# Will this change to a Trainium2 kernel pass its check?

The kernel runs 3 model parts in a row (persimmon, moonl, qwen317) on the 8 cores of one Trainium2 chip. It is written with Tile and Bass and kept as a source tree under src/, which a build step joins into one file. The check builds it, runs it in the instruction-level simulator with the race detector on, and compares the outputs with a reference. The source before the change passes.

## The change

~~~diff
--- a/src/persimmon/norm_in.py
+++ b/src/persimmon/norm_in.py
@@ -30,6 +30,7 @@
     gain, bias = (lambda k: m.norm_cols[:, 0, k : k + 1]), (lambda k: m.norm_cols[:, 1, k : k + 1])
     marks, _ = flip_rows(job, block, ROWS, BLOCKS, banks, out, gain, bias, (normed, job.tables_ready))
     job.result([out], marks)
+    return marks
 def arrange(job, half):
     m, marks = job.mem, []
     src = getattr(m, f"first{half}")
--- a/src/persimmon/opening.py
+++ b/src/persimmon/opening.py
@@ -14,7 +14,9 @@
             for half, batch in enumerate(batches):
                 plan.load_own_rows(job, half, j, batch)
         self.own = [[b.landed()] for b in batches]
-        plan.load_inputs(job)
+        plan.load_norm_columns(job)
+        job.wqkv_marks = [[], []]
+        plan.load_projections(job, 0)
         tables.load(job)
         self.rows, self.angles = Batch(job, job.act, "rows_landed"), Batch(job, job.act, "angles_landed")
         plan.load_rows(job, self.rows, self.angles)
@@ -29,7 +31,9 @@
             tables.cast(job)
             norm_in.columns(job)
         job.pe_ready = job.tables_ready
-        norm_in.flip_half(job, half, normed, m.banks[4:6] if half else m.banks[6:8])
+        flipped = norm_in.flip_half(job, half, normed, m.banks[4:6] if half else m.banks[6:8])
+        if half:
+            plan.load_projections(job, 1, flipped)
     def spread(self, vectors):
         tables.vectors(self.job, vectors)
         spread_rows(self.job, self.rows.landed(), self.angles.landed(), self.mem.banks[6:8])
--- a/src/persimmon/plan.py
+++ b/src/persimmon/plan.py
@@ -65,17 +65,17 @@
     put("room", (128, 32), F32, 210528, (0, 11))
     put("room2", (128, 32), F32, 210656, (0, 11))
     put("eps", (128, 2), F32, 210784, (0, 11))
-def load_inputs(job):
-    m, ins, load = job.mem, job.ins, job.stream.load
-    job.touch(m.wqkv, m.norm_cols16)
+def load_norm_columns(job):
+    m, ins = job.mem, job.ins
+    job.touch(m.norm_cols16)
     cols = ((j, ins[f"persimmon_{n}"].rearrange("(p k) -> p k", k=16)) for j, n in enumerate(("g_a", "b_a")))
-    job.norm_cols_marks = [load(m.norm_cols16[:, j, :], src) for j, src in cols]
-    job.wqkv_marks = [[], []]
-    for part in range(2):
-        for j, n in enumerate("qkv"):
-            w = ins[f"persimmon_w_{n}"].rearrange("(p k) c -> p k c", k=16)
-            ks = slice(8 * part, 8 * part + 8)
-            job.wqkv_marks[part].append(load(m.wqkv[:, j, ks, :], w[:, ks, :]))
+    job.norm_cols_marks = [job.stream.load(m.norm_cols16[:, j, :], src) for j, src in cols]
+def load_projections(job, part, after=()):
+    m, ks = job.mem, slice(8 * part, 8 * part + 8)
+    job.touch(m.wqkv)
+    for j, n in enumerate("qkv"):
+        w = job.ins[f"persimmon_w_{n}"].rearrange("(p k) c -> p k c", k=16)
+        job.wqkv_marks[part].append(job.stream.load(m.wqkv[:, j, ks, :], w[:, ks, :], after))
 def load_rows(job, batch, angles):
     m, ins, at = job.mem, job.ins, 0
     job.touch(m.small_rows, m.angles)
~~~

## Review

The diff splits load_inputs in src/persimmon/plan.py and issues the second half of wqkv late, after marks from flip_half. This look greps for the names in the hunks: which lines call load_inputs, touch or read wqkv, use wqkv_marks, and define job.touch and the stream's load?

~~~text
$ grep -rnE 'load_inputs|wqkv|norm_cols|def touch|def load\b|def load\(|stream\.load|\.stream =|flip_half|load_projections' src
src/qwen317/project.py:8:    job.touch(m.h3T, m.wqkv3, m.qk3, m.v3, m.turned3, m.crossed3, m.junk3, m.qkr3, m.stats3, m.turn3, m.pick, bank.pair)
src/qwen317/project.py:9:    hold(pe, job.h3_ready, bank.free, *job.wqkv3_marks)
src/qwen317/project.py:12:        last = pe.matmul(out, m.h3T[:, k, :], m.wqkv3[:, k, :], start=k == 0, stop=k == BLOCKS - 1)
src/qwen317/plan.py:13:    put("wqkv3", (128, 16, 512), BF16, 57344, (10, 11))
src/qwen317/plan.py:45:        job.kcache_marks[i] = job.stream.load(m.kcache[:, 4 * i : 4 * i + 4, :], src[:, 4 * i : 4 * i + 4], after)
src/qwen317/plan.py:50:    job.vcache_marks = [job.stream.load(m.vcache[:, 4 * i : 4 * i + 4], src[:, 4 * i : 4 * i + 4], after) for i in range(4)]
src/qwen317/plan.py:52:    m, load = job.mem, job.stream.load
src/qwen317/plan.py:53:    job.touch(m.wqkv3, m.wo3)
src/qwen317/plan.py:54:    job.wqkv3_marks = []
src/qwen317/plan.py:57:        job.wqkv3_marks.append(load(m.wqkv3[:, :, at : at + width], w, after))
src/qwen317/plan.py:61:    m, ins, load = job.mem, job.ins, job.stream.load
src/moonl/plan.py:60:def load_projections(job, after):
src/moonl/plan.py:61:    m, ins, load = job.mem, job.ins, job.stream.load
src/moonl/plan.py:86:    job.wo2_mark = job.stream.load(m.wo2[:], wo, after)
src/moonl/plan.py:88:    m, load = job.mem, job.stream.load
src/moonl/plan.py:100:    job.wdn2_marks[part] = job.stream.load(m.wdn2[:, ks, :], w[:, ks, :], after)
src/schedule.py:20:        opened = persimmon_program.opening(job, VECTORS, lambda mark: moonl_plan.load_projections(job, [mark]))
src/common/stream.py:6:    def load(self, dst, src, after=()):
src/common/stream.py:17:    def load(self, dst, src):
src/common/tables.py:9:def load(job):
src/common/job.py:14:        self.stream = Stream(self, depth=12)
src/common/job.py:30:    def touch(self, *tensors):
src/persimmon/norm_in.py:11:    job.touch(m.norm_cols16, m.norm_cols)
src/persimmon/norm_in.py:12:    hold(job.dve, *job.norm_cols_marks)
src/persimmon/norm_in.py:13:    job.norm_cols_ready = job.V.tick(job.dve.tensor_copy(m.norm_cols[:], m.norm_cols16[:]))
src/persimmon/norm_in.py:23:def flip_half(job, half, normed, banks):
src/persimmon/norm_in.py:26:    job.touch(src, m.norm_cols)
src/persimmon/norm_in.py:27:    hold(job.dve, job.norm_cols_ready)
src/persimmon/norm_in.py:28:    hold(job.act, job.norm_cols_ready)
src/persimmon/norm_in.py:30:    gain, bias = (lambda k: m.norm_cols[:, 0, k : k + 1]), (lambda k: m.norm_cols[:, 1, k : k + 1])
src/persimmon/opening.py:17:        plan.load_inputs(job)
src/persimmon/opening.py:32:        norm_in.flip_half(job, half, normed, m.banks[4:6] if half else m.banks[6:8])
src/persimmon/plan.py:20:    put("wqkv", (128, 3, 16, 256), BF16, 49152, (0, 0))
src/persimmon/plan.py:39:    put("norm_cols16", (128, 2, 16), BF16, 179968, (0, 0))
src/persimmon/plan.py:40:    put("norm_cols", (128, 2, 16), F32, 180032, (0, 0))
src/persimmon/plan.py:68:def load_inputs(job):
src/persimmon/plan.py:69:    m, ins, load = job.mem, job.ins, job.stream.load
src/persimmon/plan.py:70:    job.touch(m.wqkv, m.norm_cols16)
src/persimmon/plan.py:72:    job.norm_cols_marks = [load(m.norm_cols16[:, j, :], src) for j, src in cols]
src/persimmon/plan.py:73:    job.wqkv_marks = [[], []]
(51 lines in all)
~~~

The grep placed wqkv at 49152 in src/persimmon/plan.py line 20, load at src/common/stream.py line 6 and touch at src/common/job.py line 30; it printed no call of persimmon's load_inputs but opening.py line 17. This look reads stream.py: which semaphores and queue does load use, and how does it treat the after marks?

~~~text
$ cat -n src/common/stream.py | sed -n '1,60p'
1	from src.common.order import Mark, hold
2	class Stream:
3	    def __init__(self, job, depth):
4	        self.job, self.depth, self.count = job, depth, 0
5	        self.sems = [job.tc.alloc_semaphore(f"load{i}") for i in range(depth)]
6	    def load(self, dst, src, after=()):
7	        sp, lap, sem = self.job.sp, self.count // self.depth, self.sems[self.count % self.depth]
8	        if lap:
9	            sp.wait_ge(sem, 16 * lap)
10	        hold(sp, *after)
11	        sp.dma_start(dst, src).then_inc(sem, 16)
12	        self.count += 1
13	        return Mark(sem, 16 * lap + 16)
14	class Batch:
15	    def __init__(self, job, engine, name):
16	        self.engine, self.sem, self.count = engine, job.tc.alloc_semaphore(name), 0
17	    def load(self, dst, src):
18	        self.engine.dma_start(dst, src).then_inc(self.sem, 16)
19	        self.count += 1
20	    def landed(self):
21	        return Mark(self.sem, 16 * self.count)
~~~

The grep named src/persimmon/opening.py lines 17 and 32 as the two call sites that the diff changes. This look reads the file: in what program order do loads, flips, and later steps run, and which loads come between the old place and the new place of part 1?

~~~text
$ cat -n src/persimmon/opening.py | sed -n '1,75p'
1	from src.common import norms, tables
2	from src.common.stream import Batch
3	from src.persimmon import norm_in, plan
4	from src.persimmon.qkv import project
5	from src.persimmon.rotate import Rotation, spread_rows
6	from src.persimmon.rotate import tables as turn_tables
7	class Opening:
8	    def __init__(self, job):
9	        m = self.mem = job.mem
10	        self.job = job
11	        job.touch(m.rows0, m.rows1)
12	        batches = [Batch(job, engine, f"own_rows{half}") for half, engine in enumerate((job.sp, job.act))]
13	        for j in range(3):
14	            for half, batch in enumerate(batches):
15	                plan.load_own_rows(job, half, j, batch)
16	        self.own = [[b.landed()] for b in batches]
17	        plan.load_inputs(job)
18	        tables.load(job)
19	        self.rows, self.angles = Batch(job, job.act, "rows_landed"), Batch(job, job.act, "angles_landed")
20	        plan.load_rows(job, self.rows, self.angles)
21	        job.act.preload_act_table_set("natural_log_exp_and_others")
22	        norms.constants(job)
23	        job.v_marks, job.qkT_marks = [None] * 6, [None] * 6
24	        self.rotation, self.sets, self.full, self.flipped = Rotation(job), {}, {}, {}
25	    def norm(self, half):
26	        job, m = self.job, self.mem
27	        normed = norm_in.norm_half(job, half, self.own[half])
28	        if not half:
29	            tables.cast(job)
30	            norm_in.columns(job)
31	        job.pe_ready = job.tables_ready
32	        norm_in.flip_half(job, half, normed, m.banks[4:6] if half else m.banks[6:8])
33	    def spread(self, vectors):
34	        tables.vectors(self.job, vectors)
35	        spread_rows(self.job, self.rows.landed(), self.angles.landed(), self.mem.banks[6:8])
36	        turn_tables(self.job)
37	    def arrange(self, half):
38	        marks = norm_in.arrange(self.job, half)
39	        if half:
40	            plan.load_weights(self.job, marks[-2:])
41	        self.flipped.update(dict.fromkeys(range(3 * half, 3 * half + 3), marks))
42	    def banks(self, t):
43	        return (self.mem.banks[t], self.mem.banks[3 + t]) if t < 3 else (self.mem.banks[1], self.mem.banks[3])
44	    def all(self, t):
45	        self.full[t] = project(self.job, t, self.flipped[t], *self.banks(t))
46	    def quarter(self, t, i):
47	        self.full[t] = project(self.job, t, self.flipped[t], *self.banks(t), range(4 * i, 4 * i + 4))
48	    def begin(self, t):
49	        self.sets[t] = self.rotation.begin(t, self.full[t], *self.banks(t))
50	    def measure(self, t):
51	        self.rotation.measure(self.sets[t])
52	    def finish(self, t):
53	        self.rotation.finish(self.sets[t])
54	    def flip(self, t, bank):
55	        self.rotation.flip(t, self.sets[t], self.mem.banks[bank])
56	    def projections(self, vectors):
57	        self.arrange(0)
58	        self.all(0)
59	        self.spread(vectors)
60	        self.begin(0)
61	        self.all(1)
62	        self.arrange(1)
63	        self.measure(0)
64	        self.begin(1)
65	        self.finish(0)
66	        self.all(2)
67	        self.measure(1)
68	        self.begin(2)
69	        self.finish(1)
70	        self.flip(0, 7)
71	        tables.columns(self.job, self.mem.banks[6])
72	    def close(self):
73	        plan.load_bias_rows(self.job, [self.sets[5].summed, self.sets[5].ready])
74	        self.job.result([self.mem.hT], [self.full[5]])
~~~

The grep placed wqkv in src/persimmon/plan.py line 20 with span (0, 0). This look reads the memory plan: which other tiles overlap bytes of wqkv, with which spans, and do they live in a phase that the late load may now meet?

~~~text
$ cat -n src/persimmon/plan.py | sed -n '1,80p'
1	import concourse.bass as bass
2	from src.common import attend
3	from src.common.arena import BF16, F32
4	EIGHT = ("core_a", "core_b", "hbm")
5	SHARDS = {
6	    **{f"persimmon_w_{n}": (None, EIGHT) for n in ("q", "k", "v", "up")},
7	    **{f"persimmon_b_{n}": (EIGHT,) for n in ("q", "k", "v", "up")},
8	    **{f"persimmon_w_{n}": (EIGHT, None) for n in ("o", "down")},
9	}
10	VECTORS = [f"persimmon_{n}" for n in ("g_m", "b_m", "b_up")]
11	def place(mem):
12	    put = mem.place
13	    put("first0", (128, 8, 16, 48), BF16, 0, (0, 0))
14	    put("first1", (128, 8, 16, 48), BF16, 12288, (0, 0))
15	    put("gathered0", (128, 8, 16, 48), BF16, 24576, (1, 4))
16	    put("gathered1", (128, 8, 16, 48), BF16, 36864, (1, 4))
17	    put("hT", (128, 16, 768), BF16, 24576, (0, 0))
18	    for i in range(6):
19	        put(f"recv{i}", (128, 2048), BF16, 4096 * i, (1, 11))
20	    put("wqkv", (128, 3, 16, 256), BF16, 49152, (0, 0))
21	    put("wup", (128, 16, 1024), BF16, 73728, (0, 4))
22	    put("wdn", (128, 8, 2048), BF16, 106496, (0, 6))
23	    put("wo", (128, 2, 2048), BF16, 139264, (0, 2))
24	    put("qkT", (128, 4, 768), BF16, 147456, (1, 2))
25	    put("v", (128, 6, 256), BF16, 153600, (0, 2))
26	    put("hidT", (128, 8, 6, 128), BF16, 139264, (3, 6))
27	    for i in range(2):
28	        put(f"qk{i}", (128, 8, 64), F32, 156672 + 2048 * i, (0, 0))
29	        put(f"turned{i}", (128, 8, 64), F32, 160768 + 2048 * i, (0, 0))
30	        put(f"squares{i}", (128, 8, 64), F32, 164864 + 2048 * i, (0, 0))
31	        put(f"crossed{i}", (128, 8, 32), F32, 168960 + 1024 * i, (0, 0))
32	        put(f"qkr{i}", (128, 512), BF16, 171008 + 1024 * i, (0, 0))
33	        put(f"qk_sums{i}", (128, 16), F32, 180288 + 64 * i, (0, 1))
34	    put("turn_a", (128, 6, 2, 64), F32, 206432, (0.5, 0.5))
35	    put("turn_b", (128, 6, 2, 32), F32, 193536, (0.5, 0.5))
36	    put("angles", (128, 2, 6, 16), BF16, 177792, (0, 0))
37	    put("head_gain", (128, 2, 64), F32, 183744, (0, 0))
38	    put("small_rows", (1, 896), BF16, 184256, (0, 0))
39	    put("norm_cols16", (128, 2, 16), BF16, 179968, (0, 0))
40	    put("norm_cols", (128, 2, 16), F32, 180032, (0, 0))
41	    put("qkv_bias", (128, 768), BF16, 195072, (0.5, 0.5))
42	    put("normed0", (48, 2048), BF16, 147456, (0, 0))
43	    put("normed1", (48, 2048), BF16, 173056, (0, 0))
44	    put("table32", (128, 560), F32, 181248, (0, 0))
45	    put("vec_rows", (128, 128), BF16, 183488, (0, 0))
46	    put("res0", (48, 2048), F32, 156672, (1, 5))
47	    put("res1", (48, 2048), F32, 164864, (1, 7))
48	    for i in range(2):
49	        put(f"relu{i}", (128, 384), F32, 151552 + 1536 * i, (3, 4))
50	    attend.place(mem, "p_", 173056, (1, 2))
51	    for i in range(3):
52	        put(f"send{i}", (128, 2048), BF16, 181248 + 4096 * i, (1, 10))
53	    put("firstT0", (128, 16, 48), BF16, 193536, (0, 0))
54	    put("firstT1", (128, 16, 48), BF16, 195072, (0, 0))
55	    put("flipped0", (128, 16, 48), BF16, 193536, (1, 4))
56	    put("flipped1", (128, 16, 48), BF16, 195072, (1, 4))
57	    put("rows0", (48, 2048), BF16, 196608, (0, 11))
58	    put("rows1", (48, 2048), BF16, 200704, (0, 11))
59	    for t, at in enumerate((39936, 45056, 124160, 173056, 98304, 102400)):
60	        put(f"page{t}", (128, 2048), BF16, at, (9, 9))
61	    put("table16", (128, 560), BF16, 204800, (0, 11))
62	    put("vec_cols", (128, 128), F32, 205920, (0, 11))
63	    put("bias_rows", (33, 2048), BF16, 206432, (1, 7))
64	    put("ones", (33, 128), BF16, 211776, (0, 7))
65	    put("room", (128, 32), F32, 210528, (0, 11))
66	    put("room2", (128, 32), F32, 210656, (0, 11))
67	    put("eps", (128, 2), F32, 210784, (0, 11))
68	def load_inputs(job):
69	    m, ins, load = job.mem, job.ins, job.stream.load
70	    job.touch(m.wqkv, m.norm_cols16)
71	    cols = ((j, ins[f"persimmon_{n}"].rearrange("(p k) -> p k", k=16)) for j, n in enumerate(("g_a", "b_a")))
72	    job.norm_cols_marks = [load(m.norm_cols16[:, j, :], src) for j, src in cols]
73	    job.wqkv_marks = [[], []]
74	    for part in range(2):
75	        for j, n in enumerate("qkv"):
76	            w = ins[f"persimmon_w_{n}"].rearrange("(p k) c -> p k c", k=16)
77	            ks = slice(8 * part, 8 * part + 8)
78	            job.wqkv_marks[part].append(load(m.wqkv[:, j, ks, :], w[:, ks, :]))
79	def load_rows(job, batch, angles):
80	    m, ins, at = job.mem, job.ins, 0
~~~

stream.py holds SP on the after marks before the DMA and again on a lap of twelve semaphores; opening.py moves part 1 into norm(1); plan.py shows wqkv ends at 49152 + 3*16*256*2 = 73728, where wup begins. Hazards: a matmul read without the part 1 mark, SP blocking, semaphore reuse, foreign tiles. opening.py line 4 imports project: does it wait on wqkv_marks[1]?

~~~text
$ cat -n src/persimmon/qkv.py | sed -n '1,50p'
1	from src.common.order import hold
2	from src.persimmon.config import BLOCKS, COLS
3	def project(job, t, flipped, qk_bank, v_bank, blocks=range(BLOCKS)):
4	    m, pe = job.mem, job.pe
5	    job.touch(m.hT, m.wqkv, qk_bank.pair, v_bank.pair)
6	    if blocks.start == 0:
7	        hold(pe, qk_bank.free, v_bank.free)
8	    for k in blocks:
9	        hold(pe, flipped[k])
10	        if k % 8 == 0:
11	            hold(pe, *job.wqkv_marks[k // 8])
12	        rows, first, last = m.hT[:, k, 128 * t : 128 * t + 128], k == 0, k == BLOCKS - 1
13	        pe.matmul(qk_bank.f32, rows, m.wqkv[:, 0:2, k, :], start=first, stop=last)
14	        end = pe.matmul(v_bank.f32[:, :COLS], rows, m.wqkv[:, 2, k, :], start=first, stop=last)
15	    return job.P.tick(end)
~~~

project holds PE on wqkv_marks[0] at k = 0 and wqkv_marks[1] at k = 8 (qkv.py lines 10 and 11), provided the list is filled before project is built. opening.py shows norm and projections as separate methods. The first grep named schedule.py line 20: in which order are norm(0), norm(1), arrange and project called, and what else is issued between?

~~~text
$ cat -n src/schedule.py | sed -n '1,60p'
1	from src import ending, handover
2	from src.moonl import plan as moonl_plan
3	from src.moonl import program as moonl_program
4	from src.persimmon import plan as persimmon_plan
5	from src.persimmon import program as persimmon_program
6	from src.qwen317 import plan as qwen317_plan
7	VECTORS = persimmon_plan.VECTORS + moonl_plan.VECTORS + qwen317_plan.VECTORS
8	TILES = (0, 1, 3, 4, 2)
9	def run(job):
10	    persimmon_plan.place(job.mem)
11	    moonl_plan.place(job.mem)
12	    qwen317_plan.place(job.mem)
13	    m = job.mem
14	    buffers = [m.gathered0, m.gathered1, m.tokens0, m.tokens1, m.latent0, m.latent1, m.partials3]
15	    buffers += m.numbered("recv", range(6)) + m.numbered("page", range(6)) + m.numbered("leaf", range(5))
16	    def raised(mark):
17	        moonl_plan.load_gate_up(job, [mark])
18	        moonl_plan.load_attention(job, [mark])
19	    with job.tc.manual_schedule():
20	        opened = persimmon_program.opening(job, VECTORS, lambda mark: moonl_plan.load_projections(job, [mark]))
21	        with job.exchange.block([t[:] for t in buffers], sends=35):
22	            persimmon_program.attention_and_up(job, *opened, raised)
23	            units, steps, projected = handover.down_and_entry(job, TILES)
24	            moonl_program.attention_and_middle(job, TILES, steps, ending.cover(job))
25	            ending.run(job, projected, units.read)
~~~

schedule.py line 20 runs persimmon_program.opening with a callback that issues moonl's projection loads on a mark, but the order of norm and project does not stand there. schedule.py line 5 names src.persimmon.program. Does opening call norm(1) before the first project, and what does it put on SP around that point?

~~~text
$ cat -n src/persimmon/program.py | sed -n '1,60p'
1	from src.common.attend import advance, finish
2	from src.persimmon import attention, middle, mlp
3	from src.persimmon.opening import Opening
4	def opening(job, vectors, projected):
5	    m, x, waiting = job.mem, job.exchange, []
6	    def step():
7	        done = next(steps)
8	        if done:
9	            job.result([done[1]], done[2])
10	            waiting.append(done[:2])
11	    with x.block([m.first0[:], m.first1[:]], sends=2):
12	        with job.section():
13	            first = Opening(job)
14	            first.norm(0)
15	        x.gather(m.first0[:], m.firstT0[:])
16	        with job.section():
17	            first.norm(1)
18	        x.gather(m.first1[:], m.firstT1[:])
19	    with job.section():
20	        first.projections(vectors)
21	        steps = attention.begin(job).tiles(range(6), job.send_rows)
22	        advance(steps, 2)
23	        for t in (3, 4, 5):
24	            for i in range(4):
25	                first.quarter(t, i)
26	                step()
27	                if i == 0:
28	                    first.flip(t - 2, 7)
29	                    first.measure(t - 1)
30	                if i == 1:
31	                    first.finish(t - 1)
32	            first.begin(t)
33	        projected(first.full[5])
34	        step()
35	        first.flip(4, 7)
36	        first.measure(5)
37	        step()
38	        step()
39	        first.finish(5)
40	        step()
41	        first.flip(5, 7)
42	        first.close()
43	    return first.own, steps, waiting
44	def attention_and_up(job, own, steps, waiting, raised):
45	    m, x = job.mem, job.exchange
46	    received = m.numbered("recv", range(6))
47	    for t, rows in waiting:
48	        x.scatter(received[t][:], rows[:])
49	    for t in range(len(waiting), 6):
50	        if t == 4:
51	            with job.section():
52	                advance(steps, 1)
53	                normed = middle.norm_rows(job, 0, own[0], m.ring(0, 1, 7))
54	                middle.flip_half(job, 0, normed, m.banks[0:2])
55	            x.gather(m.gathered0[:], m.flipped0[:])
56	        with job.section():
57	            _, rows, copies = finish(steps)
58	            job.result([rows], copies)
59	        x.scatter(received[t][:], rows[:])
60	    assert next(steps, None) is None
~~~

program.py lines 12 to 20: norm(1) stands in a second section, with x.gather of firstT0 before and firstT1 after it, and projections in a third, so wqkv_marks[1] is filled before project. The section boundary now splits wqkv's loads. job.py line 30 holds touch: what do section, touch and result add or wait for at a boundary?

~~~text
$ cat -n src/common/job.py | sed -n '1,75p'
1	from contextlib import contextmanager
2	from src.common.arena import Arena
3	from src.common.exchange import Exchange
4	from src.common.order import Clock, hold
5	from src.common.stream import Stream
6	class Job:
7	    def __init__(self, tc, ins, outs):
8	        self.tc, self.nc, self.ins, self.outs = tc, tc.nc, ins, outs
9	        nc = tc.nc
10	        self.pe, self.dve, self.act, self.pool, self.sp = nc.tensor, nc.vector, nc.scalar, nc.gpsimd, nc.sync
11	        self.P, self.V, self.A, self.G = (Clock(tc, f"{n}_count") for n in ("pe", "dve", "act", "pool"))
12	        self.mem = Arena(nc)
13	        self.early, self.late = tc.alloc_semaphore("section_open"), tc.alloc_semaphore("section_result")
14	        self.stream = Stream(self, depth=12)
15	        self.exchange = Exchange(self)
16	        self.rank, self.rank_on_act = self.sp.partition_id(), self.act.partition_id()
17	        self.done, self.results, self.sends = None, [], 0
18	    @contextmanager
19	    def section(self):
20	        self.done, self.results = {(self.early, 1): [], (self.late, 1): []}, []
21	        with self.tc.tile_critical(done=self.done):
22	            self.pe.nop().then_inc(self.early, 1)
23	            yield
24	            hold(self.pool, *self.results)
25	            self.pool.nop().then_inc(self.late, 1)
26	        self.done = None
27	    def send_rows(self, tile=None):
28	        self.sends = self.sends % 3 + 1
29	        return getattr(self.mem, f"send{self.sends - 1}")
30	    def touch(self, *tensors):
31	        listed = self.done[self.early, 1]
32	        for t in tensors:
33	            if all(t.name != x.name for x in listed):
34	                listed.append(t[:])
35	    def result(self, tensors, marks):
36	        self.done[self.late, 1] += [t[:] for t in tensors]
37	        self.results += marks
~~~

job.py lines 22 to 25 and 30 to 37: touched tensors hang on section_open, results on section_result, and the section hands over after a Pool hold on the flip marks. Whether the marks outlive their section is open. stream.py line 1 and job.py line 4 import from src.common.order: how do Clock, Mark and hold count, and does anything reset or skip a wait?

~~~text
$ cat -n src/common/order.py | sed -n '1,60p'
1	from typing import NamedTuple
2	class Mark(NamedTuple):
3	    sem: object
4	    n: int
5	class Clock:
6	    def __init__(self, tc, name):
7	        self.sem, self.n = tc.alloc_semaphore(name), 0
8	    def tick(self, inst):
9	        inst.then_inc(self.sem, 1)
10	        self.n += 1
11	        return Mark(self.sem, self.n)
12	def hold(engine, *marks):
13	    for m in marks:
14	        if m is not None:
15	            engine.wait_ge(m.sem, m.n)
16	class Ring:
17	    def __init__(self, items):
18	        self.items, self.k = list(items), 0
19	    def next(self):
20	        self.k += 1
21	        return self.items[(self.k - 1) % len(self.items)]
22	class Slot:
23	    def __init__(self, t):
24	        self.t, self.free = t, None
~~~

order.py lines 5 to 15: clock counts never drop in these lines and hold emits one wait_ge per mark that is not None, skipping a None (line 14). SP thus waits for each mark that flip_half now returns. The diff's first hunk lies in norm_in.py; which bytes and engines do norm_half, flip_half and arrange use, and does any step before those marks need SP?

~~~text
$ cat -n src/persimmon/norm_in.py | sed -n '1,60p'
1	from concourse import mybir
2	from src.common.flip import flip_rows
3	from src.common.norms import layer_stats
4	from src.common.order import hold
5	from src.persimmon.config import BLOCKS, EPS
6	Op, Act = mybir.AluOpType, mybir.ActivationFunctionType
7	ROWS = 48
8	ON_ACT = (2, 5, 8, 11, 14)
9	def columns(job):
10	    m = job.mem
11	    job.touch(m.norm_cols16, m.norm_cols)
12	    hold(job.dve, *job.norm_cols_marks)
13	    job.norm_cols_ready = job.V.tick(job.dve.tensor_copy(m.norm_cols[:], m.norm_cols16[:]))
14	def norm_half(job, half, arrived):
15	    m, dve = job.mem, job.dve
16	    x, out = getattr(m, f"rows{half}"), getattr(m, f"normed{half}")
17	    job.touch(x, out, m.room)
18	    hold(dve, *arrived)
19	    parts = [x[:, 512 * i : 512 * i + 512] for i in range(4)]
20	    mean, scale, ready = layer_stats(job, parts, EPS, m.room[:ROWS, :])
21	    hold(dve, ready)
22	    return job.V.tick(dve.tensor_scalar(out[:], x[:], mean, scale, Op.subtract, Op.mult))
23	def flip_half(job, half, normed, banks):
24	    m = job.mem
25	    src, out = getattr(m, f"normed{half}"), getattr(m, f"firstT{half}")
26	    job.touch(src, m.norm_cols)
27	    hold(job.dve, job.norm_cols_ready)
28	    hold(job.act, job.norm_cols_ready)
29	    block = lambda k: src[:].rearrange("p (c k) -> p k c", k=BLOCKS)[:, k, :]
30	    gain, bias = (lambda k: m.norm_cols[:, 0, k : k + 1]), (lambda k: m.norm_cols[:, 1, k : k + 1])
31	    marks, _ = flip_rows(job, block, ROWS, BLOCKS, banks, out, gain, bias, (normed, job.tables_ready))
32	    job.result([out], marks)
33	def arrange(job, half):
34	    m, marks = job.mem, []
35	    src = getattr(m, f"first{half}")
36	    job.touch(m.hT)
37	    for k in range(BLOCKS):
38	        dst = m.hT[:, k, 384 * half : 384 * half + 384].rearrange("p (t r i) -> p r t i", t=3, r=8)
39	        part = src[:, :, k, :].rearrange("p r (t i) -> p r t i", i=16)
40	        if k in ON_ACT:
41	            marks.append(job.A.tick(job.act.activation(dst, part, Act.Copy)))
42	        else:
43	            marks.append(job.V.tick(job.dve.tensor_copy(dst, part)))
44	    job.result([src], [marks[-1], marks[-2]])
45	    return marks
~~~

norm_in.py: norm_half and flip_half issue no SP instruction themselves, and flip_half's marks come from flip_rows with inputs normed and tables_ready. Still open is what sits on SP between the two sections: program.py line 15 calls x.gather, and job.py line 3 imports Exchange. Which engines carry gather and block?

~~~text
$ cat -n src/common/exchange.py | sed -n '1,70p'
1	from contextlib import contextmanager
2	from concourse import mybir
3	from concourse.replica_groups import get_cc_xor_peer_info
4	CORES = 8
5	ALL = [list(range(CORES))]
6	class Exchange:
7	    def __init__(self, job):
8	        self.job, self.call, self.used = job, None, 0
9	    @contextmanager
10	    def block(self, buffers, sends):
11	        with self.job.tc.collective(replica_groups=ALL, sems=sends, shared_outs=buffers) as self.call:
12	            self.used = 0
13	            yield
14	    def send(self, dst, src, **pattern):
15	        sem = self.call.sems[self.used]
16	        self.used += 1
17	        count = self.call.remote_dma_broadcast_einops(dst, src, remote_sem=sem, **pattern)
18	        self.call.wait_inc(sem, count, acquire=[dst])
19	    def scatter(self, dst, src):
20	        self.send(dst, src, rearrange="R (S i) n -> S (R i) n")
21	    def gather(self, dst, src):
22	        self.send(dst, src, repeat="R p k i -> S p R k i")
23	    def stack_rows(self, dst, src):
24	        self.send(dst, src, repeat="R p n -> S (R p) n")
25	    def to_first(self, pages):
26	        sem = self.call.sems[self.used]
27	        self.used += 1
28	        for arm in self.job.tc.SwitchCoreId([mybir.EngineType.Pool], n=128):
29	            rank = arm.logical % CORES
30	            first = arm.logical - rank
31	            if rank:
32	                peer = get_cc_xor_peer_info(arm.logical, rank)
33	                to = dict(pid=peer.peer_pid, routing_id=peer.peer_routing_id, dma_engine_mask=peer.peer_dma_mask)
34	                for page, rows in pages:
35	                    self.call.remote_dma(page[16 * rank : 16 * rank + 16, :], rows, remote_sem=sem, **to)
36	            else:
37	                masks = [get_cc_xor_peer_info(first + r, r).peer_dma_mask for r in range(1, CORES)]
38	                count = len(pages) * sum(m.bit_count() for m in masks)
39	                self.call.wait_inc(sem, count, acquire=[page[:] for page, _ in pages])
40	    def store(self, out, pages, tiles):
41	        for t, (page, rows) in zip(tiles, pages):
42	            self.job.sp.dma_start(out[128 * t : 128 * t + 16, :], rows)
43	            self.job.sp.dma_start(out[128 * t + 16 : 128 * t + 128, :], page[16:, :])
~~~

exchange.py lines 21 and 14 to 18 hand gather to call.remote_dma_broadcast_einops and wait_inc without naming an engine, so that question is only partly answered. Also open: the waits behind the flip marks and the loads of tables.load, moved ahead of part 1. norm_in.py line 2 and opening.py line 1 lead to src/common: which holds and SP uses stand there?

~~~text
$ grep -rnE '\bsp\b|stream|load\(|hold\(|tables_ready|def flip_rows|def cast|def layer_stats' src/common
src/common/flip.py:4:def flip_rows(job, block, rows, blocks, banks, out, gain, bias=None, wait=()):
src/common/flip.py:7:    hold(pe, *wait)
src/common/flip.py:11:        hold(pe, bank.free)
src/common/flip.py:15:        hold(job.dve if which else job.act, full)
src/common/products.py:6:    hold(pe, *wait)
src/common/products.py:10:        hold(pe, bank.free)
src/common/products.py:15:            hold(job.dve, full)
src/common/products.py:18:            hold(job.act, full)
src/common/warm.py:5:        hold(job.pe, job.tables_ready, bank.free)
src/common/stream.py:6:    def load(self, dst, src, after=()):
src/common/stream.py:7:        sp, lap, sem = self.job.sp, self.count // self.depth, self.sems[self.count % self.depth]
src/common/stream.py:9:            sp.wait_ge(sem, 16 * lap)
src/common/stream.py:10:        hold(sp, *after)
src/common/stream.py:11:        sp.dma_start(dst, src).then_inc(sem, 16)
src/common/stream.py:17:    def load(self, dst, src):
src/common/tables.py:4:from src.common.stream import Batch
src/common/tables.py:9:def load(job):
src/common/tables.py:17:    batch.load(job.mem.table32[:], source[:, :])
src/common/tables.py:19:def cast(job):
src/common/tables.py:22:    hold(job.dve, job.table_landed)
src/common/tables.py:23:    job.tables_ready = job.V.tick(job.dve.tensor_copy(m.table16[:], m.table32[:]))
src/common/tables.py:38:        batch.load(m.vec_rows[at : at + n, :], src.rearrange("(n p) -> n p", p=P))
src/common/tables.py:44:    hold(job.pe, job.tables_ready, job.vec_landed, bank.free)
src/common/tables.py:46:    hold(job.dve, flipped)
src/common/order.py:12:def hold(engine, *marks):
src/common/fold.py:11:        hold(pe, bank.free)
src/common/fold.py:18:        hold(dve, full)
src/common/exchange.py:42:            self.job.sp.dma_start(out[128 * t : 128 * t + 16, :], rows)
src/common/exchange.py:43:            self.job.sp.dma_start(out[128 * t + 16 : 128 * t + 128, :], page[16:, :])
src/common/job.py:5:from src.common.stream import Stream
src/common/job.py:10:        self.pe, self.dve, self.act, self.pool, self.sp = nc.tensor, nc.vector, nc.scalar, nc.gpsimd, nc.sync
src/common/job.py:14:        self.stream = Stream(self, depth=12)
src/common/job.py:16:        self.rank, self.rank_on_act = self.sp.partition_id(), self.act.partition_id()
src/common/job.py:24:            hold(self.pool, *self.results)
src/common/attend.py:59:        hold(pe, *(b.free for b in u.banks), *self.view.score_marks(u.tile))
src/common/attend.py:73:        hold(job.dve, u.scored)
src/common/attend.py:75:        hold(job.act, maxed, u.probs.free)
src/common/attend.py:81:        hold(dve, u.exped)
src/common/attend.py:83:        hold(dve, inverted)
src/common/attend.py:87:        hold(pe, ready, u.bank.free)
(51 lines in all)
~~~

The grep showed tables.load on a Batch of its own (tables.py line 17) and the flip's holds on PE, DVE and ACT (flip.py lines 7, 11, 15), though its list was cut at 40 of 51 lines. Stream slots keep their numbers: 2 + 3 + 3 = 8 of 12. The library's section boundary and collective engines remain unread. Does the changed kernel pass?

## Verdict

1. The change moves the three part 1 loads of wqkv from the first section into norm(1) in the second (program.py lines 12 to 17) and makes SP wait for flip_half's marks.
2. Read before load: qkv.py lines 10 and 11 hold PE on wqkv_marks[k // 8], so k = 8 waits on part 1. The list is filled in norm(1), before projections builds project (program.py lines 17 and 20). Closed.
3. Semaphores: the numbering is unchanged. Two norm columns, three part 0 loads and three part 1 loads take slots 0 to 7 of depth 12 (job.py line 14), all in lap 0; tables.load uses a Batch (tables.py line 17), and load_weights follows in arrange(1). Closed.
4. Bytes: wqkv covers 49152 to 73728; hT ends at 49152 and wup begins at 73728. Moonl's projection loads come after full[5] (program.py line 33), hence after PE has waited for every part. Parts 0 and 1 write different k slices. Closed on these lines.
5. SP blocking weighs most. The flips wait for rows, norm columns and tables, whose loads are issued before the new hold (opening.py lines 12 to 20); flip.py's holds stand on PE, DVE and ACT. A cycle through SP is unlikely.
6. Open: the library's treatment of touching wqkv in two sections, and the engines that carry gather, were not read. Likely harmless, since the order stays forward.

Forecast: passes.

## The check

~~~text
tile_stack_persimmon_moonl_qwen317.py: 43 modules, 1908 lines
Relative error of output 0 in the simulator: 3.856e-03
Relative error of output 1 in the simulator: 5.331e-03
Relative error of output 2 in the simulator: 5.075e-03
1 passed
~~~

## What the pass rests on

The check answered that the changed kernel passes, with relative errors of 3.856e-03, 5.331e-03 and 5.075e-03. The weightiest guard in the lines read is the hold on wqkv_marks[1] at k = 8 in qkv.py lines 10 and 11. Does anything else order the late part 1 loads before the matmuls that read those slices?

qkv.py lines 10 and 11 make PE wait at k = 0 for part 0 of wqkv and at k = 8 for part 1. After the change, part 1 is loaded only once the flips of half 1 are done, and touch ties wqkv to section_open, which says nothing of a landed DMA. With the wait kept at k = 0 alone, tile 0's matmuls at k = 8 to 15 should read slices that no semaphore orders after SP's DMA writes. The failure should be a data race on wqkv, or a read of unwritten bytes if the DMA lands later.

~~~diff
--- a/src/persimmon/qkv.py
+++ b/src/persimmon/qkv.py
@@ -7,7 +7,7 @@
         hold(pe, qk_bank.free, v_bank.free)
     for k in blocks:
         hold(pe, flipped[k])
-        if k % 8 == 0:
+        if k == 0:
             hold(pe, *job.wqkv_marks[k // 8])
         rows, first, last = m.hT[:, k, 128 * t : 128 * t + 128], k == 0, k == BLOCKS - 1
         pe.matmul(qk_bank.f32, rows, m.wqkv[:, 0:2, k, :], start=first, stop=last)
~~~

The check should fail with a RaceCondition between a DMA write to wqkv and a PE matmul that reads it at k = 8 or later; an uninitialized read of wqkv is the less likely form.

~~~text
tile_stack_persimmon_moonl_qwen317.py: 43 modules, 1908 lines
E   concourse.bass_interp.WorkerRaceCondition: Worker process crashed during simulation: 1 (exit code 1), 2 (exit code 1), 3 (exit code 1), 4 (exit code 1), 5 (exit code 1), 6 (exit code 1), 7 (exit code 1), 8 (exit code 1)
E   Worker 1 raised bass_rust.RaceCondition: Single-core race (core 0)
E   READ(timed_kernel/wqkv_109) without proper synchronization with prior op WRITE(timed_kernel/wqkv_109) that updates load5 to 16, but this READ only waited on load5 >= 0. The prior op is SDMA packets on HWDGE queue of SP (qSPDynamicHW) engines 0,1,2,3,4,5,6,7,8,9,10,11,12,13,14,15 (#8 on engine 0).
E   Prior Instruction I-405 :  SP DMACopy wait:S[section_open]>=1 out=[dt.bfloat16@timed_kernel/wqkv_109_set+2048:[[12288, 128], [1, 2048]]] in=[dt.bfloat16@persimmon_w_q_set+2048:[[4096, 128], [1, 2048]]] queue=qSPDynamicHW mode=Copy oob_is_err=True cce_op=AluOpType.bypass single_packet=False ant_dge_precooked=True  update:S[load5]+=16 layer=timed_kernel
E   Current Instruction I-466 :  PE Matmult wait:S[act_count]>=9 out=[dt.float32@pair0_set:[[1024, 128], [1, 512]]] in=[dt.bfloat16@timed_kernel/wqkv_109_set+2048:[[12288, 128], [4096, 2], [1, 256]], dt.bfloat16@timed_kernel/hT_102_set+6144:[[12288, 128], [1, 128]]] start_tensor_calc=False stop_tensor_calc=False tile_size=(128, 128) tile_position=(0, 0)  layer=timed_kernel
E   Prior WRITE AP: PhysicalAccessPattern(ap=[[12288, 128], [1, 2048]], offset=2048, dtype=dt.bfloat16, dynamic_ap_info=None, memref='timed_kernel/wqkv_109', memsetref='timed_kernel/wqkv_109_set', shape_register=None, bass_ap=None)
E   Current READ AP: PhysicalAccessPattern(ap=[[12288, 128], [4096, 2], [1, 256]], offset=2048, dtype=dt.bfloat16, dynamic_ap_info=None, memref='timed_kernel/wqkv_109', memsetref='timed_kernel/wqkv_109_set', shape_register=None, bass_ap=None)
E   Shadow view of prior WRITE:180
E   Shadow view of current READ:263
E   Prior Instruction Traceback:
E     File "test_sim_stack_persimmon_moonl_qwen317.py", line 1161, in test_tile_stack_persimmon_moonl_qwen317
E       _rtest()
E     File "test_sim_stack_persimmon_moonl_qwen317.py", line 867, in test_tile_stack_persimmon_moonl_qwen317
E       _ret = tile_stack_persimmon_moonl_qwen317_kernel(tc, ins, outs)
E     File "src/main.py:9, in tile_stack_persimmon_moonl_qwen317_kernel
E       schedule__run(common_job__Job(tc, ins, outs))
E     File "src/schedule.py:20, in schedule__run
E       opened = persimmon_program__opening(job, schedule__VECTORS, lambda mark: moonl_plan__load_projections(job, [mark]))
E     File "src/persimmon/program.py:17, in persimmon_program__opening
E       first.norm(1)
E     File "src/persimmon/opening.py:36, in norm
E       persimmon_plan__load_projections(job, 1, flipped)
E     File "src/persimmon/plan.py:78, in persimmon_plan__load_projections
E       job.wqkv_marks[part].append(job.stream.load(m.wqkv[:, j, ks, :], w[:, ks, :], after))
E     File "src/common/stream.py:11, in load
E       sp.dma_start(dst, src).then_inc(sem, 16)
E   Current Instruction Traceback:
E     File "test_sim_stack_persimmon_moonl_qwen317.py", line 1161, in test_tile_stack_persimmon_moonl_qwen317
E       _rtest()
E     File "test_sim_stack_persimmon_moonl_qwen317.py", line 867, in test_tile_stack_persimmon_moonl_qwen317
E       _ret = tile_stack_persimmon_moonl_qwen317_kernel(tc, ins, outs)
E     File "src/main.py:9, in tile_stack_persimmon_moonl_qwen317_kernel
E       schedule__run(common_job__Job(tc, ins, outs))
E     File "src/schedule.py:20, in schedule__run
E       opened = persimmon_program__opening(job, schedule__VECTORS, lambda mark: moonl_plan__load_projections(job, [mark]))
E     File "src/persimmon/program.py:20, in persimmon_program__opening
E       first.projections(vectors)
E     File "src/persimmon/opening.py:62, in projections
E       self.all(0)
E     File "src/persimmon/opening.py:49, in all
...
E     File "src/persimmon/qkv.py:13, in persimmon_qkv__project
E       pe.matmul(qk_bank.f32, rows, m.wqkv[:, 0:2, k, :], start=first, stop=last)
E   caused by RuntimeError: in instruction I-466: OpDebugInfo(OpDebugInfoData { op_name: None, tensorizer_id: None, filename: Some("tile_stack_persimmon_moonl_qwen317.py"), lineno: Some(1514), bass_funcname: Some("persimmon_qkv__project"), kernel_name: Some("test_tile_stack_persimmon_moonl_qwen317:timed_kernel"), 
E   (The other workers' errors are in this exception's `raised`, and on stderr.)
1 failed
~~~

## Why

The change passes with PE still ordered behind the late load. In src/persimmon/qkv.py lines 10 and 11, project holds PE at k = 8 on wqkv_marks[1], marks on the load semaphores that SP's DMAs increment (src/common/stream.py line 11); norm(1) fills that list before projections runs (src/persimmon/program.py lines 17 and 20). With the hold kept at k = 0 alone, the check raised RaceCondition: PE's matmul I-466 read wqkv with load5 awaited only to >= 0, while SP's write I-405 takes load5 to 16. That run isolates the part 1 wait; the runs do not isolate the new SP hold on the flip marks or the added touch of wqkv. In these runs, the kernel passed with PE waiting for part 1's load marks before reading those slices, and raced without that wait.

Read before the verdict: src/common/stream.py:1-60, src/persimmon/opening.py:1-75, src/persimmon/plan.py:1-80, src/persimmon/qkv.py:1-50, src/schedule.py:1-60, src/persimmon/program.py:1-60, src/common/job.py:1-75, src/common/order.py:1-60, src/persimmon/norm_in.py:1-60, src/common/exchange.py:1-70.
